# Will this change to a Trainium2 kernel pass its check?

The kernel runs 3 model parts in a row (tinystar, lstm, stablelm) on the 8 cores of one Trainium2 chip. It is written with Tile and Bass and kept as a source tree under src/, which a build step joins into one file. The check builds it, runs it in the instruction-level simulator with the race detector on, and compares the outputs with a reference. The source before the change passes.

## The change

~~~diff
--- a/src/common/norm.py
+++ b/src/common/norm.py
@@ -1,18 +1,17 @@
 from src.common.types import P, Act, Alu
-def stats(s, c, chunks, p, eps):
-    nc = s.lanes.nc
+def stats(s, chunks, p, eps):
     for i, x in enumerate(chunks):
-        s.dve.mark(nc.vector.bn_stats(p.st[:, i, :], x))
-    finish_stats(s, c, p, eps)
-def finish_stats(s, c, p, eps):
+        s.dve.mark(s.lanes.nc.vector.bn_stats(p.st[:, i, :], x))
+    finish_stats(s, p, eps)
+def finish_stats(s, p, eps):
     nc = s.lanes.nc
     s.dve.wait_self()
     s.dve.mark(nc.vector.bn_aggr(p.mv[:], p.st[:]))
     s.dve.wait_self()
-    n = s.dve.mark(nc.vector.tensor_scalar(p.rstd[:], p.mv[:, 1:2], eps, None, Alu.add))
-    s.pool.wait(s.dve, n)
-    n = s.pool.mark(nc.gpsimd.tensor_tensor(p.rstd[:], p.rstd[:], c.minus_half[:], Alu.pow))
-    s.dve.wait(s.pool, n)
+    s.dve.mark(nc.vector.tensor_scalar(p.rstd[:], p.mv[:, 1:2], eps, None, Alu.add))
+    s.done(s.dve, p.st, p.mv, p.rstd)
+def power(lanes, c, p):
+    lanes.nc.gpsimd.tensor_tensor(p.rstd[:], p.rstd[:], c.minus_half[:], Alu.pow)
 def centre(s, out, x, p):
     return s.dve.mark(s.lanes.nc.vector.tensor_scalar(out, x, p.mv[:, 0:1], p.rstd[:, 0:1], Alu.subtract, Alu.mult))
 def turn(s, c, bank, ps, tiles, ready):
--- a/src/duet.py
+++ b/src/duet.py
@@ -1,3 +1,4 @@
+from src.common import norm
 from src.common.order import Section
 from src.lstm import cell, project, start, steps
 from src.stablelm import attend, heads, load, output
@@ -26,10 +27,11 @@
         return lambda s: project.pair(s, self.arena, self.c, self.ls, i, 7)
     def first_rows(self, s):
         project.first_rows(s, self.arena, self.c, self.ls, 6)
-    def normed(self, s):
-        ready = heads.statistics(s, self.c, self.sl)
-        heads.turned(s, self.arena, self.c, self.sl, ready)
+    def statistics(self, s):
+        heads.statistics(s, self.sl)
         load.own_input(s, self.c, self.sl, self.own[4])
+    def turned(self, s):
+        heads.turned(s, self.arena, self.c, self.sl)
     def qkv(self, part):
         return lambda s: heads.project(s, self.arena, self.c, self.sl, part)
     def spread(self, s):
@@ -40,8 +42,8 @@
             (self.second_drive, self.own_inputs(0), self.turn(2), self.by_step(2), self.by_step(3), self.pump(1)),
             (self.own_inputs(1), self.drive(1, range(4)), self.turn(2), self.pump(1)),
             (self.project(0), self.first_rows, self.turn(2), self.by_step(4), self.pump(1)),
-            (self.by_step(5), self.own_inputs(2), self.drive(2, range(4)), self.turn(2), self.pump(1)),
-            (self.normed, self.by_step(6), self.turn(2), self.pump(1)),
+            (self.by_step(5), self.own_inputs(2), self.drive(2, range(4)), self.statistics, self.turn(2), self.pump(1)),
+            (self.turned, self.by_step(6), self.turn(2), self.pump(1)),
             (self.by_step(7), self.own_inputs(3), self.drive(3, range(4)), self.qkv(0), self.pump(1)),
             (self.qkv(1), self.project(1), self.turn(1), self.pump(1)),
             (self.spread, self.project(2), self.turn(2), self.pump(1)),
@@ -56,14 +58,19 @@
             steps.run(lanes, arena, c, ls, n, self.exchange, pieces)
             if n == 2:
                 self.exchange.gather(sl.x[:], ls.first[:])
+            if n == 3:
+                norm.power(lanes, c, sl)
+            if n == 5:
+                lanes.nc.gpsimd.memset(sl.qx[:], 0.0)
         with Section(lanes, "last_rows") as s:
             self.keys.turn(s, 32 - self.keys.next)
             self.stream.pump(s, len(self.stream.loads) - self.stream.sent)
             self.project(3)(s)
+        for px in sl.px:
+            lanes.nc.gpsimd.memset(px[:], 0.0)
         send_outputs()
         with Section(lanes, "decode") as s:
             d = attend.Decode(s, arena, c, sl)
-            d.prepare()
             for g in range(4):
                 d.scores(g)
             for g in range(4):
--- a/src/schedule.py
+++ b/src/schedule.py
@@ -21,7 +21,7 @@
     keys = stablelm_load.cache(sl.keys, ins["stablelm_k_past"])
     values = stablelm_load.cache(sl.values, ins["stablelm_v_past"])
     w_q, w_k, w_v, w_o = stablelm_load.weights(ins, sl)
-    return [*first, *second[:3], *keys[:2], *second[3:], *lstm_load.loads(ins, c, ls), w_q, w_k, w_v, *keys[2:], *values[:4],
+    return [*first, *second[:3], *keys[:2], *second[3:9], w_q, w_k, *second[9:], w_v, *lstm_load.loads(ins, c, ls), *keys[2:], *values[:4],
             w_o, *values[4:]]
 def run(tc, ins, outs):
     nc = tc.nc
--- a/src/stablelm/attend.py
+++ b/src/stablelm/attend.py
@@ -5,13 +5,6 @@
     def __init__(self, s, arena, c, p):
         self.s, self.nc, self.arena, self.c, self.p = s, s.lanes.nc, arena, c, p
         self.scored, self.turned, self.weighed, self.spreads, self.mixed, self.taken = ({} for _ in range(6))
-    def prepare(self):
-        s, p = self.s, self.p
-        for px in p.px:
-            s.pool.wait_self()
-            s.pool.mark(self.nc.gpsimd.memset(px[:], 0.0))
-        self.cleared = s.pool.n
-        s.done(s.pool, *p.px)
     def scores(self, g):
         s, nc, p = self.s, self.nc, self.p
         ps = self.arena.bank(g)
@@ -56,7 +49,6 @@
         s.dve.mark(nc.vector.tensor_scalar(p.weights[:, g, :], p.weights[:, g, :], col(4), None, Alu.mult))
         s.dve.mark(nc.vector.tensor_tensor(col(5), col(2), col(4), Alu.mult))
         s.dve.wait_self()
-        s.dve.wait(s.pool, self.cleared)
         src = p.weights[:, g, :].rearrange("p (r s k) -> p r s k", r=2, s=2)
         out = p.px[g][:].rearrange("p b r (h s) -> p h r s b", s=2)
         for h in range(HEADS):
--- a/src/stablelm/heads.py
+++ b/src/stablelm/heads.py
@@ -1,14 +1,15 @@
 from src.common import norm
 from src.common.types import P, Act, Alu, Axis
 from src.stablelm.config import BATCH, E, EPS, GROUPS, HALF, HEADS, KT, OWN, PER, ROT
-def statistics(s, c, p):
+def halves(p):
     x = p.x[:].rearrange("b r n -> b (r n)")
-    norm.stats(s, c, [x[:, h * 512:(h + 1) * 512] for h in range(2)], p, EPS)
-    s.done(s.pool, p.rstd, c.minus_half)
-    ready = [norm.centre(s, p.xn[:, h * 512:(h + 1) * 512], x[:, h * 512:(h + 1) * 512], p) for h in range(2)]
-    s.done(s.dve, p.st, p.mv, p.rstd, p.xn, p.x)
-    return ready
-def turned(s, arena, c, p, ready):
+    return [x[:, h * 512:(h + 1) * 512] for h in range(2)]
+def statistics(s, p):
+    norm.stats(s, halves(p), p, EPS)
+    s.done(s.dve, p.x)
+def turned(s, arena, c, p):
+    ready = [norm.centre(s, p.xn[:, h * 512:(h + 1) * 512], x, p) for h, x in enumerate(halves(p))]
+    s.done(s.dve, p.mv, p.rstd, p.xn, p.x)
     for h, lane in enumerate((s.dve, s.act)):
         ps = arena.bank16(6 + h)
         n = norm.turn(s, c, 6 + h, ps, [p.xn[:, k * P:(k + 1) * P] for k in range(4 * h, 4 * h + 4)], ready[h])
@@ -72,8 +73,6 @@
     return k
 def spread(s, arena, c, p, ready):
     nc = s.lanes.nc
-    n = s.pool.mark(nc.gpsimd.memset(p.qx[:], 0.0))
-    s.done(s.pool, p.qx)
     s.pe.wait(s.act, ready)
     for u, (lane, do) in enumerate(((s.dve, nc.vector.tensor_copy), (s.act, nc.scalar.copy))):
         ps = arena.bank16(6 + u)
@@ -82,7 +81,6 @@
             last = nc.tensor.transpose(ps[:, i * P:(i + 1) * P], p.qd[:, 2 * u + i, :], c.ident[:])
         k = s.pe.mark(last)
         lane.wait(s.pe, k)
-        lane.wait(s.pool, n)
         src = ps[:, 0:2 * P].rearrange("p (h b) -> p h b", b=BATCH)
         out = p.qx[:].rearrange("p b (h s) -> p s h b", s=2)
         for t in range(2):
--- a/src/tinystar/attend.py
+++ b/src/tinystar/attend.py
@@ -1,45 +1,50 @@
 from src.common.order import Section
 from src.common.types import P, Act, Alu, Axis
 from src.tinystar.config import E, GROUPS, JT, PER, ROWS, upper
+PASS = (0, 2, 1, 3)
 class Attend:
     def __init__(self, s, arena, c, p, l):
         self.s, self.nc, self.arena, self.c, self.p, self.l = s, s.lanes.nc, arena, c, p, l
-        self.scored, self.topped, self.based, self.turned, self.weighed, self.mixed, self.ended = ({} for _ in range(7))
+        self.scored, self.topped, self.based, self.turned, self.weighed, self.mixed = ({} for _ in range(6))
+        self.rowed, self.inverted, self.ended = ({} for _ in range(3))
+        self.order = [(g, m) for g in range(GROUPS) for m in PASS]
         self.chunks = []
     def keys(self):
         s, nc, p, kvall = self.s, self.nc, self.p, self.p.kvall[self.l]
         by_tile = lambda rows: kvall[rows].rearrange("p r (j i) -> p j r i", i=16)
         out = lambda t, rows, j: t[rows, j:j + 4, :].rearrange("p j (r i) -> p j r i", i=16)
         low, high = slice(0, E), slice(E, P)
-        for j in (0, 4):
-            self.keyed = s.act.mark(nc.scalar.copy(out(p.kt, low, j), by_tile(low)[:, j:j + 4]))
-            n = s.pool.mark(nc.gpsimd.tensor_copy(out(p.vrow, high, j), by_tile(high)[:, j:j + 4]))
-        s.done(s.pool, p.vrow, kvall)
-        s.done(s.act, p.kt, kvall)
-        s.pe.wait(s.pool, n)
+        for t, rows in ((p.kt, low), (p.vrow, high)):
+            for j in (0, 4):
+                n = s.act.mark(nc.scalar.copy(out(t, rows, j), by_tile(rows)[:, j:j + 4]))
+            if t is p.kt:
+                self.keyed = n
+        s.done(s.act, p.kt, p.vrow, kvall)
+        s.pe.wait(s.act, n)
         ps = self.arena.bank16(7)
         for j in range(JT):
             last = nc.tensor.transpose(ps[:, j * E:(j + 1) * E], p.vrow[high, j, :], self.c.ident[high, high])
         n = s.pe.mark(last)
         s.act.wait(s.pe, n)
         self.valued = s.act.mark(nc.scalar.copy(p.vt[:, :, 0:E], ps[:, 0:JT * E].rearrange("p (j e) -> p j e", e=E)))
-    def score(self, g, m):
-        s, nc, p, n = self.s, self.nc, self.p, 4 * g + m
+    def score(self, n):
+        s, nc, p, (g, m) = self.s, self.nc, self.p, self.order[n]
         if n >= 2:
             s.pe.wait(s.dve, self.topped[n - 2])
         lhs = p.qt[0:E, g, m * P:(m + 1) * P]
         keys = p.kvall[self.l][0:E].rearrange("p r (j i) -> p j r i", i=16)
         nj = 2 * m + 2
         for b in range(0, nj, 4):
-            tiles = min(4, nj - b)
-            out, last = self.arena.bank(2 * (n % 2) + b // 4), b + 4 >= nj
+            tiles, last = min(4, nj - b), b + 4 >= nj
+            out = self.arena.bank(b // 4 if m > 1 else 2)
             nc.tensor.matmul(out[:, 0:tiles * P], lhsT=lhs, rhs=keys[:, b:b + tiles], start=True, stop=not last)
         self.scored[n] = s.pe.mark(nc.tensor.matmul(out[:, (tiles - 2) * P:tiles * P], lhsT=self.c.ident[:], rhs=p.mask[:], start=False, stop=True))
-    def top(self, g, m):
-        s, n = self.s, 4 * g + m
+    def top(self, n):
+        s, (g, m) = self.s, self.order[n]
         s.dve.wait(s.pe, self.scored[n])
-        ps = self.arena.bank(2 * (n % 2), 2)[:, 0:(2 * m + 2) * P]
-        self.topped[n] = s.dve.mark(self.nc.vector.reduce_max(self.p.top[:, n:n + 1], ps, axis=Axis.X, negate=True))
+        ps = self.arena.bank(0, 2) if m > 1 else self.arena.bank(2)
+        col = self.p.top[:, 4 * g + m:4 * g + m + 1]
+        self.topped[n] = s.dve.mark(self.nc.vector.reduce_max(col, ps[:, 0:(2 * m + 2) * P], axis=Axis.X, negate=True))
     def chunk(self):
         n = len(self.chunks)
         if n >= 2:
@@ -82,39 +87,66 @@
             if g >= 2:
                 s.pe.wait(s.dve, self.ended[g - 2])
         first = j // 2 * P
-        out = self.arena.bank(6 + g % 2)[:, first:]
+        out = self.arena.bank(6 + g % 2)[0:E + 1, first:]
         self.mixed[g, j] = s.pe.mark(self.nc.tensor.matmul(out, lhsT=p.vt[:, j, :], rhs=p.pt[n % 4][:, 0:512 - first], start=j == 0,
                                                            stop=j == JT - 1, skip_group_check=True))
-    def end(self, g):
+    def invert(self, g):
         s, nc, p = self.s, self.nc, self.p
-        ps, inv = self.arena.bank(6 + g % 2), p.inv[g % 2]
-        s.dve.wait(s.pe, self.mixed[g, JT - 1])
-        s.dve.mark(nc.vector.reciprocal(inv[:], ps[E:P, :]))
+        s.act.wait(s.pe, self.mixed[g, JT - 1])
+        n = s.act.mark(nc.scalar.copy(p.sums[E:E + 1, :], self.arena.bank(6 + g % 2)[E:E + 1, :]))
+        s.pe.wait(s.act, n)
+        if g:
+            s.pe.wait(s.dve, self.inverted[g - 1])
+        ps = self.arena.bank(3)[:, 0:4]
+        for m in range(4):
+            last = nc.tensor.matmul(ps[:, m:m + 1], lhsT=p.sums[E:E + 1, m * P:(m + 1) * P], rhs=p.one[E:E + 1, :], start=m == 0, stop=m == 3,
+                                    skip_group_check=True)
+        n = s.pe.mark(last)
+        s.dve.wait(s.pe, n)
+        self.inverted[g] = s.dve.mark(nc.vector.reciprocal(p.inv[:], ps))
+        if g:
+            s.dve.wait(s.pe, self.rowed[g - 1])
         s.dve.wait_self()
+        for m in range(4):
+            n = s.dve.mark(nc.vector.tensor_scalar(p.diag[:, m, :], self.c.ident[:], p.inv[:, m:m + 1], None, Alu.mult))
+        self.diagonal = n
+    def divide(self, g):
+        s, nc, p = self.s, self.nc, self.p
+        ps = self.arena.bank(6 + g % 2)
+        s.pe.wait(s.dve, self.diagonal)
+        for m in range(4):
+            last = nc.tensor.matmul(ps[E:P, m * P:(m + 1) * P], lhsT=p.ones[:], rhs=p.diag[:, m, :], start=m == 0, stop=m == 3, skip_group_check=True)
+        self.rowed[g] = s.pe.mark(last)
+        s.act.wait(s.pe, self.rowed[g])
+        if g:
+            s.act.wait(s.dve, self.ended[g - 1])
+        s.dve.wait(s.act, s.act.mark(nc.scalar.copy(p.wide[:], ps[E:P, :])))
         view = lambda t: t.rearrange("p (m h i) -> p h m i", h=PER, i=ROWS)
         heads = [upper(4 * g + h) for h in range(PER)]
         for u in sorted({u for u, _ in heads}):
             h0, n = [u for u, _ in heads].index(u), sum(v == u for v, _ in heads)
             k = heads[h0][1]
-            out = p.mix[u * E:(u + 1) * E, k:k + n, :].rearrange("p k (m i) -> p k m i", i=ROWS)
             for i in range(n):
-                self.ended[g] = s.dve.mark(nc.vector.tensor_tensor(out[:, i], view(ps[0:E, :])[:, h0 + i], view(inv[:])[:, h0 + i], Alu.mult))
+                out = p.mix[u * E:(u + 1) * E, k + i, :].rearrange("p (m i) -> p m i", i=ROWS)
+                s.dve.mark(nc.vector.tensor_tensor(out, view(ps[0:E, :])[:, h0 + i], view(p.wide[:])[:, h0 + i], Alu.mult))
+        self.ended[g] = s.dve.n
     def finish(self):
         s, p, (b01, b23, b45, b67) = self.s, self.p, self.arena.pairs
         s.done(s.pe, p.qt, p.kt, p.kvall[self.l], p.vrow, p.vt, p.top, p.mask, p.maskt, self.c.ident, *p.pt, b01, b23, b45, b67)
-        s.done(s.act, p.vt, *p.pt, b45, b67)
-        s.done(s.dve, p.qt, p.mix, p.top, *p.inv, b01, b23, b45, b67)
+        s.done(s.pe, p.sums, p.one, p.ones, p.diag)
+        s.done(s.act, p.vt, p.sums, p.wide, *p.pt, b45, b67)
+        s.done(s.dve, p.qt, p.mix, p.top, p.inv, p.diag, p.wide, b01, b23, b45, b67)
 def run(lanes, arena, c, p, l, stream, loads):
     with Section(lanes, f"attend{l}") as s:
         a = Attend(s, arena, c, p, l)
-        a.score(0, 0)
+        a.score(0)
         s.sp.wait(s.pe, a.scored[0])
         stream.pump(s, loads)
-        a.top(0, 0)
-        for m in range(1, 4):
-            a.score(0, m)
-            a.top(0, m)
-            if m == 1:
+        a.top(0)
+        for n in range(1, 4):
+            a.score(n)
+            a.top(n)
+            if n == 1:
                 a.keys()
         a.base(0)
         for g in range(GROUPS):
@@ -123,12 +155,17 @@
                 a.weigh(g, j)
                 if j:
                     a.mix(g, j - 1)
+                if j == 1 and g:
+                    a.invert(g - 1)
+                if j == 3 and g:
+                    a.divide(g - 1)
                 if j % 2 and g + 1 < GROUPS:
-                    a.score(g + 1, j // 2)
-                    a.top(g + 1, j // 2)
+                    a.score(4 * (g + 1) + j // 2)
+                    a.top(4 * (g + 1) + j // 2)
             if g + 1 < GROUPS:
                 a.base(g + 1)
             a.mix(g, JT - 1)
-            a.end(g)
+        a.invert(GROUPS - 1)
+        a.divide(GROUPS - 1)
         a.finish()
 
--- a/src/tinystar/ffn.py
+++ b/src/tinystar/ffn.py
@@ -42,16 +42,18 @@
     return groups
 def run(lanes, arena, c, p, l, stream, loads):
     pairs = arena.pairs
-    with Section(lanes, f"ffn{l}") as s:
+    with Section(lanes, f"out{l}") as s:
         w_o = p.slots.take()
         residual(s, arena, c, p, l, p.mix, [w_o], 0, lambda k: None)
         p.slots.free(s, w_o)
-        s.done(s.pe, p.mix)
         stream.pump(s, loads[0])
-        norm.finish_stats(s, c, p, EPS)
+        norm.finish_stats(s, p, EPS)
+        s.done(s.pe, p.mix, p.rows[l], c.ones, pairs[1])
+        s.done(s.dve, pairs[1], *p.x)
+    norm.power(lanes, c, p)
+    with Section(lanes, f"ffn{l}") as s:
         tiles = normed(s, arena, c, p, l, G_M, B_M)
         s.done(s.dve, p.mv, p.xn)
-        s.done(s.pool, p.rstd, c.minus_half)
         ups = [p.slots.take() for _ in range(4)]
         groups = up(s, arena, p, l, ups, tiles)
         s.done(s.pe, p.ht, p.xn, pairs[0], pairs[2], pairs[3])
@@ -63,5 +65,6 @@
         residual(s, arena, c, p, l, p.hid, downs, D, lambda k: s.pe.wait(s.act, groups[k // 4]))
         p.slots.free(s, *downs)
         s.done(s.pe, p.hid, p.rows[l], pairs[1], c.ident, c.ones)
-        s.done(s.dve, p.st, p.rstd, p.ht, p.vec[l], pairs[1], pairs[3], *p.x)
+        norm.finish_stats(s, p, EPS)
+        s.done(s.dve, p.ht, p.vec[l], pairs[1], pairs[3], *p.x)
 
--- a/src/tinystar/layers.py
+++ b/src/tinystar/layers.py
@@ -1,12 +1,14 @@
 from src.tinystar import attend, ffn, project, start
 from src.tinystar.config import LAYERS
 def run(lanes, arena, c, p, stream, exchange, ins):
-    start.run(lanes, arena, c, p, stream, ins)
+    gap, vectors = start.run(lanes, arena, c, p, stream, ins)
     for l in range(LAYERS):
         project.run(lanes, arena, c, p, l)
         exchange.gather(p.kvall[l][:], p.kv[:])
         if l == 0:
+            start.later(lanes, arena, c, p, ins, gap, vectors)
+        attend.run(lanes, arena, c, p, l, stream, (7, 8)[l])
+        if l == 0:
             start.second_vectors(lanes, arena, c, p)
-        attend.run(lanes, arena, c, p, l, stream, (7, 6)[l])
-        ffn.run(lanes, arena, c, p, l, stream, ((1, 4, 2), (1, 1, 13))[l])
+        ffn.run(lanes, arena, c, p, l, stream, ((1, 4, 2), (1, 2, 8))[l])
 
--- a/src/tinystar/plan.py
+++ b/src/tinystar/plan.py
@@ -16,13 +16,18 @@
         self.kt = act.take("ts_kt", [E + 1, JT, P], BF16)
         self.kv = act.take("ts_kv", [P, P], BF16)
         self.vrow = act.take("ts_vrow", [P, JT, P], BF16)
-        self.vt = act.take("ts_vt", [P, JT, P], BF16)
+        self.vt = act.take("ts_vt", [P, JT, E + 1], BF16)
         self.st = act.take("ts_st", [P, 2, 6], F32)
         self.mv = act.take("ts_mv", [P, 2], F32)
         self.rstd = act.take("ts_rstd", [P, 1], F32)
         self.top = act.take("ts_top", [P, 12], BF16)
         self.pt = [act.take(f"ts_pt{i}", [P, 512], BF16) for i in range(4)]
-        self.inv = [act.take(f"ts_inv{i}", [E, 512], F32) for i in range(2)]
+        self.sums = act.take("ts_sums", [E + 1, 512], F32)
+        self.one = act.take("ts_one", [E + 1, 1], F32)
+        self.ones = act.take("ts_ones", [P, E], BF16)
+        self.inv = act.take("ts_inv", [P, 4], F32)
+        self.diag = act.take("ts_diag", [P, 4, P], BF16)
+        self.wide = act.take("ts_wide", [E, 512], F32)
         self.mix = act.take("ts_mix", [P, KT, P], BF16)
         self.hid = act.take("ts_hid", [P, FFN // P, P], BF16)
         const = arena.region("const", skip=2048)
--- a/src/tinystar/project.py
+++ b/src/tinystar/project.py
@@ -1,7 +1,7 @@
 from src.common import norm
 from src.common.order import Section
 from src.common.types import P, Act, Alu
-from src.tinystar.config import B_A, B_KV, B_Q, D, E, EPS, G_A, HALF, HEADS, KT, PER, ROWS, SCALE
+from src.tinystar.config import B_A, B_KV, B_Q, D, E, G_A, HALF, HEADS, KT, PER, ROWS, SCALE
 def normed(s, arena, c, p, l, gain, bias):
     vec = p.vec[l]
     ready = norm.centre(s, p.xn[:, 0:HALF], p.x[0][:], p)
@@ -48,14 +48,10 @@
     s.done(s.dve, p.qt, p.vec[l])
     s.done(s.act, p.qt, p.vec[l])
 def run(lanes, arena, c, p, l):
+    norm.power(lanes, c, p)
     with Section(lanes, f"project{l}") as s:
-        if l == 0:
-            norm.stats(s, c, [x[:] for x in p.x], p, EPS)
-        else:
-            norm.finish_stats(s, c, p, EPS)
         tiles = normed(s, arena, c, p, l, G_A, B_A)
-        s.done(s.dve, p.st, p.mv, p.xn, *p.x)
-        s.done(s.pool, p.rstd, c.minus_half)
+        s.done(s.dve, p.mv, p.xn, *p.x)
         keys_values(s, arena, p, l, tiles)
         s.done(s.pe, p.xn, c.ident)
         queries(s, arena, p, l, p.slots.take(), tiles)
--- a/src/tinystar/start.py
+++ b/src/tinystar/start.py
@@ -1,14 +1,18 @@
+from src.common import norm
 from src.common.order import Section
 from src.common.types import F32, P, Alu
 from src.tinystar import load
-from src.tinystar.config import E, HALF, LAYERS, NEG, ROWS
+from src.tinystar.config import E, EPS, HALF, LAYERS, NEG, ROWS
+def constants(nc, p, gap):
+    for g in range(P // ROWS):
+        nc.gpsimd.iota(gap[ROWS * g:ROWS * (g + 1), :], [[-128, 2], [-1, 8], [-8, 16]], base=0, channel_multiplier=8,
+                       allow_small_or_imprecise_dtypes=True)
+    nc.gpsimd.memset(p.vt[:, :, E:E + 1], 1.0)
+    nc.gpsimd.memset(p.one[E:E + 1, :], 1.0)
+    nc.gpsimd.memset(p.ones[:], 1.0)
+    nc.gpsimd.memset(p.kt[E:E + 1, :, :], 1.0)
 def masks(s, arena, c, p, gap):
     nc = s.lanes.nc
-    for g in range(P // ROWS):
-        s.pool.wait_self()
-        n = s.pool.mark(nc.gpsimd.iota(gap[ROWS * g:ROWS * (g + 1), :], [[-128, 2], [-1, 8], [-8, 16]], base=0, channel_multiplier=8,
-                                       allow_small_or_imprecise_dtypes=True))
-    s.dve.wait(s.pool, n)
     s.dve.mark(nc.vector.tensor_scalar(gap[:], gap[:], c.core[:, 0:1], 0.0, Alu.add, Alu.is_ge))
     s.dve.wait_self()
     n = s.dve.mark(nc.vector.tensor_scalar(p.mask[:], gap[:], 1.0, -NEG, Alu.subtract, Alu.mult))
@@ -19,7 +23,6 @@
     n = s.pe.mark(last)
     s.act.wait(s.pe, n)
     s.act.mark(nc.scalar.copy(p.maskt[:].rearrange("p j n -> p (j n)"), ps))
-    s.done(s.pool, gap)
     s.done(s.dve, gap, p.mask, c.core)
     s.done(s.act, p.maskt, arena.pairs[3])
     s.done(s.pe, arena.pairs[3])
@@ -34,16 +37,19 @@
         s.dve.wait(tokens, tokens.n)
         for h in range(2):
             s.dve.mark(nc.vector.tensor_copy(p.x[h][:], p.xn[:, h * HALF:(h + 1) * HALF]))
+        s.dve.wait_self()
+        norm.stats(s, [x[:] for x in p.x], p, EPS)
         s.done(s.dve, p.xn, *p.x)
+        load.vector_columns(s, arena, c, p, 0, 4, vectors[0])
+        s.done(s.pe, arena.pairs[2], c.ident)
+        s.done(s.dve, arena.pairs[2])
+    return gap, vectors
+def later(lanes, arena, c, p, ins, gap, vectors):
+    constants(lanes.nc, p, gap)
+    with Section(lanes, "masks") as s:
         masks(s, arena, c, p, gap)
-        load.vector_columns(s, arena, c, p, 0, 4, vectors[0])
-        for ones in (p.vt[:, :, E:P], p.kt[E:E + 1, :, :]):
-            s.pool.wait_self()
-            s.pool.mark(nc.gpsimd.memset(ones, 1.0))
-        s.done(s.pool, p.vt, p.kt)
         load.vectors(s, ins, p, 1, vectors[1])
-        s.done(s.pe, arena.pairs[2], p.mask, c.ident)
-        s.done(s.dve, arena.pairs[2])
+        s.done(s.pe, p.mask, c.ident)
 def second_vectors(lanes, arena, c, p):
     with Section(lanes, "vectors") as s:
         load.vector_columns(s, arena, c, p, 1, 5, Arrived())
~~~

## Review

The diff moves gpsimd memsets and norm.power out of Section blocks and removes s.done(s.pool, ...) lines. This grep asks where Section, done, take and pump are defined and where regions and sections are opened, over the whole of src/.

~~~text
$ grep -rnE '^class |def (done|take|region|bank|bank16|pump|free|gather|mark|wait|wait_self|__exit__|__enter__)\(|region\(|Section\(' src
src/duet.py:4:class Duet:
src/duet.py:11:    def pump(self, n):
src/duet.py:53:        with Section(lanes, "wait") as s:
src/duet.py:59:        with Section(lanes, "last_rows") as s:
src/duet.py:64:        with Section(lanes, "decode") as s:
src/tinystar/start.py:28:    gap = arena.region("act", skip=36 * 1024).take("gap", [P, 2 * P], F32)
src/tinystar/start.py:30:    with Section(lanes, "start") as s:
src/tinystar/start.py:48:    with Section(lanes, "vectors") as s:
src/tinystar/start.py:52:class Arrived:
src/tinystar/project.py:51:    with Section(lanes, f"project{l}") as s:
src/tinystar/plan.py:4:class Plan:
src/tinystar/plan.py:6:        act = arena.region("act")
src/tinystar/plan.py:10:        act = arena.region("act", skip=12 * 1024)
src/tinystar/plan.py:28:        const = arena.region("const", skip=2048)
src/tinystar/plan.py:35:        ring = arena.region("ring")
src/tinystar/ffn.py:45:    with Section(lanes, f"ffn{l}") as s:
src/tinystar/attend.py:4:class Attend:
src/tinystar/attend.py:108:    with Section(lanes, f"attend{l}") as s:
src/tinystar/out.py:4:class Out:
src/tinystar/out.py:9:    with Section(lanes, "round") as s:
src/schedule.py:40:        with Section(lanes, "sl_small") as s:
src/schedule.py:42:        with Section(lanes, "sl_columns") as s:
src/common/arena.py:12:class Region:
src/common/arena.py:15:    def take(self, name, shape, dtype):
src/common/arena.py:23:class Arena:
src/common/arena.py:31:    def region(self, name, skip=0):
src/common/arena.py:34:    def bank(self, i, n=1):
src/common/arena.py:37:    def bank16(self, i, n=1):
src/common/stream.py:2:class Load:
src/common/stream.py:5:class Slots:
src/common/stream.py:8:    def free(self, s, *tensors):
src/common/stream.py:20:    def take(self):
src/common/stream.py:23:class Stream:
src/common/stream.py:30:    def pump(self, s, n=1):
src/common/order.py:1:class Lane:
src/common/order.py:4:    def mark(self, inst, by=1):
src/common/order.py:8:    def wait(self, other, n):
src/common/order.py:12:    def wait_self(self):
src/common/order.py:14:class Lanes:
src/common/order.py:28:class Section:
(80 lines in all)
~~~

The grep located Section at src/common/order.py:28, Region at src/common/arena.py:12, Slots and Stream at src/common/stream.py:5 and 23, and gap at src/tinystar/start.py:28 in act with skip 36*1024. Which tiles of src/tinystar/plan.py, named there by the diff, lie at those act bytes?

~~~text
$ cat -n src/tinystar/plan.py | sed -n '1,60p'
1	from src.common.stream import Slots
2	from src.common.types import BF16, F32, P
3	from src.tinystar.config import B_Q, D, E, FFN, GROUPS, JT, KT, LAYERS, VECTORS
4	class Plan:
5	    def __init__(self, arena):
6	        act = arena.region("act")
7	        self.x = [act.take(f"ts_x{h}", [P, D // 2], F32) for h in range(2)]
8	        self.kvall = [act.take("ts_kvall0", [P, 8, P], BF16)]
9	        self.wkv = [act.take("ts_wkv0", [P, KT, P], BF16)]
10	        act = arena.region("act", skip=12 * 1024)
11	        self.kvall.append(act.take("ts_kvall1", [P, 8, P], BF16))
12	        self.wkv.append(act.take("ts_wkv1", [P, KT, P], BF16))
13	        self.xn = act.take("ts_xn", [P, D], BF16)
14	        self.ht = act.take("ts_ht", [P, KT, P], BF16)
15	        self.qt = act.take("ts_qt", [E + 1, GROUPS, 512], BF16)
16	        self.kt = act.take("ts_kt", [E + 1, JT, P], BF16)
17	        self.kv = act.take("ts_kv", [P, P], BF16)
18	        self.vrow = act.take("ts_vrow", [P, JT, P], BF16)
19	        self.vt = act.take("ts_vt", [P, JT, P], BF16)
20	        self.st = act.take("ts_st", [P, 2, 6], F32)
21	        self.mv = act.take("ts_mv", [P, 2], F32)
22	        self.rstd = act.take("ts_rstd", [P, 1], F32)
23	        self.top = act.take("ts_top", [P, 12], BF16)
24	        self.pt = [act.take(f"ts_pt{i}", [P, 512], BF16) for i in range(4)]
25	        self.inv = [act.take(f"ts_inv{i}", [E, 512], F32) for i in range(2)]
26	        self.mix = act.take("ts_mix", [P, KT, P], BF16)
27	        self.hid = act.take("ts_hid", [P, FFN // P, P], BF16)
28	        const = arena.region("const", skip=2048)
29	        self.mask = const.take("ts_mask", [P, 2 * P], BF16)
30	        self.maskt = const.take("ts_maskt", [P, 2, P], BF16)
31	        self.rows = [const.take(f"ts_rows{l}", [1, 2 * D], BF16) for l in range(LAYERS)]
32	        self.vrows = [const.take(f"ts_vrows{l}", [VECTORS - B_Q, P], BF16) for l in range(LAYERS)]
33	        self.vec16 = [const.take(f"ts_vec16{l}", [P, B_Q], BF16) for l in range(LAYERS)]
34	        self.vec = [const.take(f"ts_vec{l}", [P, VECTORS], F32) for l in range(LAYERS)]
35	        ring = arena.region("ring")
36	        self.slots = Slots([ring.take(f"ts_w{i}", [P, 6, D], BF16) for i in range(7)])
~~~

Plan lines 10-27 showed ts_mix and its neighbours growing from act skip 12*1024, and gap comes from skip 36*1024. What alignment and overlap tracking does src/common/arena.py apply, from the class lines listed earlier?

~~~text
$ cat -n src/common/arena.py | sed -n '1,60p'
1	from src.common.types import BF16, F32, P, U8
2	KB = 1024
3	SIZES = {F32: 4, BF16: 2, U8: 1}
4	REGIONS = {
5	    "const": (0, 17 * KB),
6	    "act": (17 * KB, 47616),
7	    "ring": (17 * KB + 47616, 63 * KB),
8	    "raw": (80 * KB + 47616, 16 * KB),
9	    "keys": (96 * KB + 47616, 64 * KB),
10	}
11	END = 160 * KB + 47616
12	class Region:
13	    def __init__(self, arena, name, start, size):
14	        self.arena, self.name, self.at, self.end = arena, name, start, start + size
15	    def take(self, name, shape, dtype):
16	        size = SIZES[dtype]
17	        for n in shape[1:]:
18	            size *= n
19	        at = self.at
20	        self.at += -(-size // 32) * 32
21	        assert self.at <= self.end, f"{name} ends {self.at - self.end} bytes behind region {self.name}"
22	        return self.arena.place(name, shape, dtype, at)
23	class Arena:
24	    def __init__(self, nc):
25	        self.nc = nc
26	        self.base = -(-nc.sbuf_base // 32) * 32
27	        self.slab = nc.alloc_sbuf_tensor("arena", [P, END + 32], U8)
28	        self.pairs = [nc.alloc_psum_tensor(f"banks{2 * i}{2 * i + 1}", [P, 1024], F32) for i in range(4)]
29	    def place(self, name, shape, dtype, at):
30	        return self.nc.alloc_sbuf_tensor_at(name, list(shape), dtype, offset=self.base + at)
31	    def region(self, name, skip=0):
32	        start, size = REGIONS[name]
33	        return Region(self, name, start + skip, size - skip)
34	    def bank(self, i, n=1):
35	        first = i % 2 * 512
36	        return self.pairs[i // 2][:, first:first + 512 * n]
37	    def bank16(self, i, n=1):
38	        return self.bank(i, n).bitcast(BF16)
~~~

The same class listing placed Lane, Lanes and Section in src/common/order.py, and the diff removes pool marks and moves gpsimd work outside Section blocks. How do Section entry, exit and done order raw instructions against instructions issued outside a Section?

~~~text
$ cat -n src/common/order.py | sed -n '1,80p'
1	class Lane:
2	    def __init__(self, engine, sem):
3	        self.engine, self.sem, self.n, self.seen = engine, sem, 0, {}
4	    def mark(self, inst, by=1):
5	        inst.then_inc(self.sem, by)
6	        self.n += by
7	        return self.n
8	    def wait(self, other, n):
9	        if n > self.seen.get(other, 0):
10	            self.engine.wait_ge(other.sem, n)
11	            self.seen[other] = n
12	    def wait_self(self):
13	        self.wait(self, self.n)
14	class Lanes:
15	    def __init__(self, tc):
16	        nc = tc.nc
17	        self.tc, self.nc = tc, nc
18	        self.pe = Lane(nc.tensor, tc.alloc_semaphore("lane_pe"))
19	        self.act = Lane(nc.scalar, tc.alloc_semaphore("lane_act"))
20	        self.dve = Lane(nc.vector, tc.alloc_semaphore("lane_dve"))
21	        self.pool = Lane(nc.gpsimd, tc.alloc_semaphore("lane_pool"))
22	        self.sp = Lane(nc.sync, None)
23	        self.dmas = []
24	    def dma(self, name):
25	        lane = Lane(None, self.tc.alloc_semaphore(name))
26	        self.dmas.append(lane)
27	        return lane
28	class Section:
29	    def __init__(self, lanes, name):
30	        self.lanes, self.name, self.keys, self.credits, self.arrivals = lanes, name, {}, {}, {}
31	        self.pe, self.act, self.dve, self.pool, self.sp = lanes.pe, lanes.act, lanes.dve, lanes.pool, lanes.sp
32	    def _all(self):
33	        return [self.pe, self.act, self.dve, self.pool, self.sp, *self.lanes.dmas]
34	    def __enter__(self):
35	        for lane in self._all():
36	            lane.n, lane.seen = 0, {}
37	        self.guard = self.lanes.tc.tile_critical(name=self.name, done=self.keys)
38	        self.guard.__enter__()
39	        return self
40	    def done(self, lane, *tensors, at=None):
41	        self.keys.setdefault((lane.sem, lane.n if at is None else at), []).extend(t[:] for t in tensors)
42	    def give(self, what, lane, n=None):
43	        self.credits.setdefault(what, []).append((lane, lane.n if n is None else n))
44	    def claim(self, lane, *what):
45	        for one in what:
46	            for other, n in self.credits.pop(one, ()):
47	                lane.wait(other, n)
48	    def arrived(self, lane, tensor):
49	        if tensor.name in self.arrivals:
50	            lane.wait(*self.arrivals[tensor.name])
51	    def load(self, lane, out, in_, *tensors, engine=None):
52	        n = lane.mark((engine or self.lanes.nc.sync).dma_start(out=out, in_=in_), 16)
53	        if tensors:
54	            self.done(lane, *tensors)
55	        return n
56	    def __exit__(self, *args):
57	        if args[0] is None:
58	            for lane in self._all():
59	                if lane.n:
60	                    self.keys.setdefault((lane.sem, lane.n), [])
61	        return self.guard.__exit__(*args)
~~~

Arena lines 15-30 showed 32-byte rounding and raw alloc_sbuf_tensor_at places; order.py lines 34-61 showed Section passing done keys to tile_critical with lane counts reset. Which docs lines say what tile_critical does with done tensors, undeclared tensors, entry waits and semaphore resets?

~~~text
$ grep -rnE tile_critical docs
(library or docs, not printed)
~~~

The docs grep pointed to docs/trainium-docs/programming-models/02-tile.md lines 86-140 for the critical section rules and done keys. Do those lines say what an instruction after the section waits for on a listed tile, and how raw places that overlap are tracked?

~~~text
$ cat -n docs/trainium-docs/programming-models/02-tile.md | sed -n '80,158p'
(library or docs, not printed)
~~~

Lines 145-158 showed that later code depending on a body's use of a tile listed in done waits for the listed value, and that alloc_sbuf_tensor_at placements on shared bytes under different names count as aliases. Plan line 36 puts Slots on ring, and the diff reorders loads and changes pump counts. How do Slots and Stream in src/common/stream.py gate a load on a freed slot?

~~~text
$ cat -n src/common/stream.py | sed -n '1,50p'
1	RING = 10
2	class Load:
3	    def __init__(self, tensor, *copies):
4	        self.tensor, self.copies = tensor, copies
5	class Slots:
6	    def __init__(self, tensors):
7	        self.tensors, self.put, self.got = tensors, 0, 0
8	    def free(self, s, *tensors):
9	        s.done(s.pe, *tensors)
10	        for t in tensors:
11	            s.give(t.name, s.pe)
12	    def load(self, view):
13	        self.put += 1
14	        t = self.tensors[(self.put - 1) % len(self.tensors)]
15	        return Load(t, (t[:], view))
16	    def halves(self, low, high):
17	        load = self.load(low)
18	        half = load.tensor.shape[0] // 2
19	        return Load(load.tensor, (load.tensor[0:half], low), (load.tensor[half:], high))
20	    def take(self):
21	        self.got += 1
22	        return self.tensors[(self.got - 1) % len(self.tensors)]
23	class Stream:
24	    def __init__(self, lanes):
25	        self.lanes = lanes
26	        self.rings = [lanes.dma(f"ring{i}") for i in range(RING)]
27	        self.loads, self.sent = [], 0
28	    def add(self, loads):
29	        self.loads += loads
30	    def pump(self, s, n=1):
31	        for load in self.loads[self.sent:self.sent + n]:
32	            lane = self.rings[self.sent % RING]
33	            s.sp.wait(lane, lane.n)
34	            s.claim(s.sp, load.tensor.name)
35	            for out, in_ in load.copies:
36	                s.load(lane, out, in_)
37	            s.done(lane, load.tensor)
38	            s.arrivals[load.tensor.name] = (lane, lane.n)
39	            self.sent += 1
~~~

The diff moves w_q and w_k ahead of second[9:], moves the qx memset out of spread and the px memsets out of decode, and moves sl statistics. The neighbour of src/tinystar/plan.py for stablelm should show regions; where do its weights, qx, px, rstd and x lie?

~~~text
$ cat -n src/stablelm/plan.py | sed -n '1,60p'
1	from src.common.types import BF16, F32, P
2	from src.stablelm.config import BATCH, CHUNK, GROUPS, HALF, HEADS, KT, OWN, PER, ROT, RUN
3	KB = 1024
4	VALUES = (("ring", 18 * KB), ("ring", 27 * KB), ("ring", 36 * KB), ("ring", 45 * KB), ("raw", 0), ("raw", 8 * KB), ("ring", 54 * KB), ("ring", 0))
5	class Plan:
6	    def __init__(self, arena):
7	        const = arena.region("const", skip=14 * KB + 512)
8	        self.rows = const.take("sl_rows", [2 * KT, P], BF16)
9	        self.vec = const.take("sl_vec", [P, 2 * KT], F32)
10	        self.bias = const.take("sl_bias", [1, 3 * OWN], BF16)
11	        self.cs16 = const.take("sl_cs16", [P, 4, ROT], BF16)
12	        self.cs = const.take("sl_cs", [P, 4, ROT], F32)
13	        self.stack = const.take("sl_stack", [P, OWN // HEADS], BF16)
14	        self.place = const.take("sl_place", [P, PER], F32)
15	        self.quarter = const.take("sl_quarter", [P, GROUPS], F32)
16	        raw = arena.region("raw")
17	        self.w = [raw.take(f"sl_w{n}", [P, KT, OWN], BF16) for n in "qk"]
18	        self.w.append(arena.region("ring", skip=54 * KB).take("sl_wv", [P, KT, OWN], BF16))
19	        self.w_o = arena.region("ring", skip=9 * KB).take("sl_w_o", [P, KT, OWN], BF16)
20	        keys = arena.region("keys")
21	        self.keys = [keys.take(f"sl_k{i}", [P, CHUNK, RUN], BF16) for i in range(BATCH // CHUNK)]
22	        self.values = [arena.region(name, skip=skip).take(f"sl_v{i}", [P, CHUNK, RUN], BF16) for i, (name, skip) in enumerate(VALUES)]
23	        early = arena.region("act")
24	        self.x = early.take("sl_x", [P, 8, P], BF16)
25	        self.xown = early.take("sl_xown", [P, OWN], BF16)
26	        self.st = early.take("sl_st", [P, 2, 6], F32)
27	        self.mv = early.take("sl_mv", [P, 2], F32)
28	        self.rstd = early.take("sl_rstd", [P, 1], F32)
29	        self.stat = early.take("sl_stat", [P, 8, GROUPS], F32)
30	        early = arena.region("act", skip=3 * KB)
31	        self.qkv = early.take("sl_qkv", [P, 3 * OWN], F32)
32	        self.rot = early.take("sl_rot", [P, 2, 8 * 2 * ROT], F32)
33	        self.qd = early.take("sl_qd", [P, HEADS, P], BF16)
34	        self.qx = early.take("sl_qx", [P, BATCH, 8], BF16)
35	        self.xn = arena.region("act", skip=43904).take("sl_xn", [P, HALF], BF16)
36	        late = arena.region("act", skip=12 * KB)
37	        self.turned = late.take("sl_turned", [P, GROUPS, P], F32)
38	        self.weights = late.take("sl_weights", [P, GROUPS, P], BF16)
39	        self.px = [late.take(f"sl_px{g}", [P, PER, 2, 8], BF16) for g in range(GROUPS)]
40	        self.y2all = late.take("sl_y2all", [P, 8, OWN], BF16)
41	        self.ht = arena.region("act", skip=26112).take("sl_ht", [P, KT, P], BF16)
42	        late = arena.region("act", skip=26112)
43	        self.m1 = late.take("sl_m1", [P, HEADS, P], BF16)
44	        self.mix32 = late.take("sl_mix32", [P, OWN], F32)
45	        self.mixb = late.take("sl_mixb", [P, OWN], BF16)
46	        self.mixt = [late.take(f"sl_mixt{i}", [P, 2, P // 2], BF16) for i in range(2)]
47	        self.y2 = late.take("sl_y2", [P, OWN], BF16)
48	        self.conv = late.take("sl_conv", [P, 2, P], F32)
49	        self.mixall = late.take("sl_mixall", [P, 8, 2, P], BF16)
~~~

The diff splits the section of src/tinystar/ffn.py and changes the loads tuples in src/tinystar/layers.py, so the order of slot takes, frees and pumps decides what second[9:] meets. In what order does this file take and free slots, and which tiles does each done list name?

~~~text
$ cat -n src/tinystar/ffn.py | sed -n '1,70p'
1	from src.common import norm
2	from src.common.order import Section
3	from src.common.types import P, Act, Alu
4	from src.tinystar.config import B_M, B_UP, D, EPS, FFN, G_M, HALF, KT
5	from src.tinystar.project import normed
6	UP_BANKS = (4, 5, 0, 1, 4, 5)
7	def residual(s, arena, c, p, l, lhs, weights, row, ready):
8	    nc, n = s.lanes.nc, 6 * len(weights)
9	    for h in range(2):
10	        cols, out = slice(h * HALF, (h + 1) * HALF), arena.bank(2 + h)[:, 0:HALF]
11	        for k in range(n):
12	            ready(k)
13	            s.arrived(s.pe, weights[k // 6])
14	            nc.tensor.matmul(out, lhsT=lhs[:, k, :], rhs=weights[k // 6][:, k % 6, cols], start=k == 0, stop=False)
15	        bias = p.rows[l][:, row + cols.start:row + cols.stop]
16	        m = s.pe.mark(nc.tensor.matmul(out, lhsT=c.ones[:, 0:P], rhs=bias, start=False, stop=True))
17	        s.dve.wait(s.pe, m)
18	        s.dve.mark(nc.vector.tensor_tensor(p.x[h][:], p.x[h][:], out, Alu.add))
19	        s.dve.wait_self()
20	        s.dve.mark(nc.vector.bn_stats(p.st[:, h, :], p.x[h][:]))
21	def up(s, arena, p, l, weights, tiles):
22	    nc, groups = s.lanes.nc, []
23	    for g, bank in enumerate(UP_BANKS):
24	        if g >= 4:
25	            s.pe.wait(s.act, groups[g - 4])
26	        for i in range(4):
27	            t = 4 * g + i
28	            w = weights[t // 6][:, :, t % 6::6]
29	            for k in range(KT):
30	                s.pe.wait(*tiles[k])
31	                last = nc.tensor.matmul(arena.bank(bank)[:, i * P:(i + 1) * P], lhsT=w[:, k, :], rhs=p.ht[:, k, :], start=k == 0, stop=k == KT - 1)
32	            if i == 3 or t % 6 == 5:
33	                n = s.pe.mark(last)
34	            if t % 6 == 5:
35	                p.slots.free(s, weights[t // 6])
36	        s.act.wait(s.pe, n)
37	        for i in range(4):
38	            t = 4 * g + i
39	            n = s.act.mark(nc.scalar.activation(p.hid[:, t, :], arena.bank(bank)[:, i * P:(i + 1) * P], Act.Gelu_apprx_tanh,
40	                                                bias=p.vec[l][:, B_UP + t:B_UP + t + 1]))
41	        groups.append(n)
42	    return groups
43	def run(lanes, arena, c, p, l, stream, loads):
44	    pairs = arena.pairs
45	    with Section(lanes, f"ffn{l}") as s:
46	        w_o = p.slots.take()
47	        residual(s, arena, c, p, l, p.mix, [w_o], 0, lambda k: None)
48	        p.slots.free(s, w_o)
49	        s.done(s.pe, p.mix)
50	        stream.pump(s, loads[0])
51	        norm.finish_stats(s, c, p, EPS)
52	        tiles = normed(s, arena, c, p, l, G_M, B_M)
53	        s.done(s.dve, p.mv, p.xn)
54	        s.done(s.pool, p.rstd, c.minus_half)
55	        ups = [p.slots.take() for _ in range(4)]
56	        groups = up(s, arena, p, l, ups, tiles)
57	        s.done(s.pe, p.ht, p.xn, pairs[0], pairs[2], pairs[3])
58	        s.done(s.act, p.ht, p.hid, p.vec[l], pairs[0], pairs[2], pairs[3])
59	        stream.pump(s, loads[1])
60	        s.sp.wait(s.pe, s.pe.n)
61	        stream.pump(s, loads[2])
62	        downs = [p.slots.take() for _ in range(4)]
63	        residual(s, arena, c, p, l, p.hid, downs, D, lambda k: s.pe.wait(s.act, groups[k // 4]))
64	        p.slots.free(s, *downs)
65	        s.done(s.pe, p.hid, p.rows[l], pairs[1], c.ident, c.ones)
66	        s.done(s.dve, p.st, p.rstd, p.ht, p.vec[l], pairs[1], pairs[3], *p.x)
~~~

The diff hunk in src/schedule.py reorders the list of tinystar, stablelm and lstm loads. What are those lists, and in what order do the parts run?

~~~text
$ cat -n src/schedule.py | sed -n '1,70p'
1	from src.common.arena import Arena
2	from src.common.consts import Consts
3	from src.common.exchange import Exchange
4	from src.common.order import Lanes, Section
5	from src.common.stream import Stream
6	from src.common.types import BF16, P
7	from src.duet import Duet
8	from src.lstm import load as lstm_load
9	from src.lstm.config import SEQS, STEPS
10	from src.lstm.plan import Plan as LstmPlan
11	from src.stablelm import load as stablelm_load
12	from src.stablelm.keys import Keys
13	from src.stablelm.plan import Plan as StablelmPlan
14	from src.tinystar import layers as tinystar
15	from src.tinystar import load as tinystar_load
16	from src.tinystar.config import D
17	from src.tinystar.plan import Plan as TinystarPlan
18	SENDS = 2 + STEPS + STEPS + 1 + 2 + 2 + 1
19	def all_loads(ins, c, ts, ls, sl):
20	    first, second = tinystar_load.loads(ins, ts, 0), tinystar_load.loads(ins, ts, 1)
21	    keys = stablelm_load.cache(sl.keys, ins["stablelm_k_past"])
22	    values = stablelm_load.cache(sl.values, ins["stablelm_v_past"])
23	    w_q, w_k, w_v, w_o = stablelm_load.weights(ins, sl)
24	    return [*first, *second[:3], *keys[:2], *second[3:], *lstm_load.loads(ins, c, ls), w_q, w_k, w_v, *keys[2:], *values[:4],
25	            w_o, *values[4:]]
26	def run(tc, ins, outs):
27	    nc = tc.nc
28	    arena, lanes = Arena(nc), Lanes(tc)
29	    ts, ls, sl = TinystarPlan(arena), LstmPlan(arena), StablelmPlan(arena)
30	    y0all = nc.dram_tensor("y0all", [P, 8, D], BF16)
31	    y1all = nc.dram_tensor("y1all", [SEQS, 8, STEPS * P], BF16)
32	    c = Consts(lanes, arena)
33	    stream = Stream(lanes)
34	    stream.add(all_loads(ins, c, ts, ls, sl))
35	    keys = Keys(lanes, arena, c, sl)
36	    buffers = [*(t[:] for t in (*ts.kvall, *ls.xt, *ls.state, sl.x, sl.mixall, sl.y2all)), y0all[:, :, :], y1all[:, :, :]]
37	    vectors = lanes.dma("sl_vectors")
38	    with Exchange(tc, SENDS, buffers) as exchange:
39	        tinystar.run(lanes, arena, c, ts, stream, exchange, ins)
40	        with Section(lanes, "sl_small") as s:
41	            stablelm_load.small(s, ins, sl, vectors)
42	        with Section(lanes, "sl_columns") as s:
43	            stablelm_load.columns(s, arena, c, sl, 4)
44	        def send_outputs():
45	            exchange.gather(y0all[:, :, :], ls.y0[:])
46	            exchange.gather(y1all[:, :, :], ls.y1[:].rearrange("b s u -> b (s u)"))
47	            nc.sync.dma_start(out=outs[0].rearrange("(i c) d -> i c d", c=8), in_=y0all[:, :, :])
48	            for n in range(STEPS):
49	                rows = outs[1][n * SEQS:(n + 1) * SEQS, :].rearrange("b (r u) -> b r u", u=P)
50	                nc.sync.dma_start(out=rows, in_=y1all[:, :, n * P:(n + 1) * P])
51	        Duet(lanes, arena, c, ls, sl, keys, stream, exchange).run(ts.x, send_outputs)
52	    nc.sync.dma_start(out=outs[2][:, :], in_=sl.y2all[:].rearrange("b r n -> b (r n)"))
~~~

Hazards: A, claim (stream.py:34) uses names, so sl_wv at ring 54 KB finds no credit given as ts_w6. B, w_q, w_k over raw. C, gap at 36 KB beside ts_wide. D, out-section done lists. E, power outside sections. F, sl_px, sl_qx clears. G, PSUM banks in divide. For A, what does tinystar_load.loads return per layer, imported at schedule.py:15?

~~~text
$ cat -n src/tinystar/load.py | sed -n '1,60p'
1	import concourse.bass as bass
2	from src.common.stream import Load
3	from src.common.types import P, Alu
4	from src.tinystar.config import B_A, B_KV, B_M, B_Q, B_UP, D, E, G_A, G_M, HEADS, KT, SCALE
5	def first(s, ins, c, p, lane):
6	    view = ins["tinystar_x"].rearrange("(i c) d -> i c d", c=8)[:, bass.ds(c.pid, 1), :]
7	    return s.load(lane, p.xn[:], view.rearrange("i c d -> i (c d)"), p.xn)
8	def key_value_weights(ins, p, l):
9	    view = lambda name: ins[name][l, :, :].rearrange("(p k) n -> p k n", k=KT)
10	    return Load(p.wkv[l], (p.wkv[l][:, :, 0:E], view("tinystar_w_k")), (p.wkv[l][:, :, E:P], view("tinystar_w_v")))
11	def vectors(s, ins, p, l, lane):
12	    act = s.lanes.nc.scalar
13	    load = lambda out, in_: s.load(lane, out, in_, engine=act)
14	    for at, name in ((G_A, "g_a"), (B_A, "b_a"), (G_M, "g_m"), (B_M, "b_m")):
15	        load(p.vec16[l][:, at:at + KT], ins["tinystar_" + name][l, :].rearrange("(p k) -> p k", k=KT))
16	    load(p.vec16[l][:, B_UP:B_Q].rearrange("p (b k) -> p b k", k=KT), ins["tinystar_b_up"][l, :].rearrange("(b p k) -> p b k", p=P, k=KT))
17	    heads = ins["tinystar_b_q"][l, :].rearrange("(h e) -> h e", e=E)
18	    for h, name in enumerate(("b_k", "b_v")):
19	        cols = slice(h * E, (h + 1) * E)
20	        load(p.vrows[l][0:HEADS, cols], heads)
21	        load(p.vrows[l][HEADS:HEADS + 1, cols], ins["tinystar_" + name][l:l + 1, :])
22	    for h, name in enumerate(("b_o", "b_down")):
23	        load(p.rows[l][0:1, h * D:(h + 1) * D], ins["tinystar_" + name][l:l + 1, :])
24	    s.done(lane, p.vrows[l], p.rows[l], p.vec16[l])
25	def vector_columns(s, arena, c, p, l, bank, lane):
26	    nc = s.lanes.nc
27	    n = HEADS + 1
28	    ps = arena.bank16(bank)[:, 0:n]
29	    s.pe.wait(lane, lane.n)
30	    k = s.pe.mark(nc.tensor.transpose(ps, p.vrows[l][:], c.ident[0:n, 0:n]))
31	    s.done(s.pe, p.vrows[l])
32	    s.dve.wait(lane, lane.n)
33	    s.dve.mark(nc.vector.tensor_copy(p.vec[l][:, 0:B_Q], p.vec16[l][:]))
34	    s.dve.wait(s.pe, k)
35	    s.dve.mark(nc.vector.tensor_scalar(p.vec[l][:, B_Q:B_KV], ps[:, 0:HEADS], SCALE, None, Alu.mult))
36	    s.dve.mark(nc.vector.tensor_copy(p.vec[l][:, B_KV:B_KV + 1], ps[:, HEADS:n]))
37	    s.done(s.dve, p.vec[l], p.vec16[l])
38	def blocks(ins, p, l):
39	    view = lambda name: ins[name][l, :, :].rearrange("(p k) n -> p k n", k=KT)
40	    up = view("tinystar_w_up")
41	    down = ins["tinystar_w_down"][l, :, :].rearrange("(b p k) n -> b p k n", p=P, k=KT)
42	    w_o = ins["tinystar_w_o"][l, :, :].rearrange("(u k e) n -> u e k n", u=2, e=E)
43	    loads = [p.slots.load(view("tinystar_w_q")), p.slots.halves(w_o[0], w_o[1])]
44	    return loads + [p.slots.load(up[:, :, b * D:(b + 1) * D]) for b in range(4)] + [p.slots.load(down[b]) for b in range(4)]
45	def loads(ins, p, l):
46	    return [key_value_weights(ins, p, l), *blocks(ins, p, l)]
~~~

Lines 45-46 with 42-44 give eleven loads per layer: the key-value load, w_q, w_o, four up, four down. So second[9] and second[10] are layer 1's last two down blocks. The diff's src/tinystar/start.py hunk stands ahead of attend0: how many loads does it pump, and does gap's section list it as done?

~~~text
$ cat -n src/tinystar/start.py | sed -n '1,60p'
1	from src.common.order import Section
2	from src.common.types import F32, P, Alu
3	from src.tinystar import load
4	from src.tinystar.config import E, HALF, LAYERS, NEG, ROWS
5	def masks(s, arena, c, p, gap):
6	    nc = s.lanes.nc
7	    for g in range(P // ROWS):
8	        s.pool.wait_self()
9	        n = s.pool.mark(nc.gpsimd.iota(gap[ROWS * g:ROWS * (g + 1), :], [[-128, 2], [-1, 8], [-8, 16]], base=0, channel_multiplier=8,
10	                                       allow_small_or_imprecise_dtypes=True))
11	    s.dve.wait(s.pool, n)
12	    s.dve.mark(nc.vector.tensor_scalar(gap[:], gap[:], c.core[:, 0:1], 0.0, Alu.add, Alu.is_ge))
13	    s.dve.wait_self()
14	    n = s.dve.mark(nc.vector.tensor_scalar(p.mask[:], gap[:], 1.0, -NEG, Alu.subtract, Alu.mult))
15	    s.pe.wait(s.dve, n)
16	    ps = arena.bank16(6)[:, 0:2 * P]
17	    for j in range(2):
18	        last = nc.tensor.transpose(ps[:, j * P:(j + 1) * P], p.mask[:, j * P:(j + 1) * P], c.ident[:])
19	    n = s.pe.mark(last)
20	    s.act.wait(s.pe, n)
21	    s.act.mark(nc.scalar.copy(p.maskt[:].rearrange("p j n -> p (j n)"), ps))
22	    s.done(s.pool, gap)
23	    s.done(s.dve, gap, p.mask, c.core)
24	    s.done(s.act, p.maskt, arena.pairs[3])
25	    s.done(s.pe, arena.pairs[3])
26	def run(lanes, arena, c, p, stream, ins):
27	    nc = lanes.nc
28	    gap = arena.region("act", skip=36 * 1024).take("gap", [P, 2 * P], F32)
29	    tokens, vectors = lanes.dma("tokens"), [lanes.dma(f"vectors{l}") for l in range(LAYERS)]
30	    with Section(lanes, "start") as s:
31	        load.first(s, ins, c, p, tokens)
32	        stream.pump(s, 2)
33	        load.vectors(s, ins, p, 0, vectors[0])
34	        s.dve.wait(tokens, tokens.n)
35	        for h in range(2):
36	            s.dve.mark(nc.vector.tensor_copy(p.x[h][:], p.xn[:, h * HALF:(h + 1) * HALF]))
37	        s.done(s.dve, p.xn, *p.x)
38	        masks(s, arena, c, p, gap)
39	        load.vector_columns(s, arena, c, p, 0, 4, vectors[0])
40	        for ones in (p.vt[:, :, E:P], p.kt[E:E + 1, :, :]):
41	            s.pool.wait_self()
42	            s.pool.mark(nc.gpsimd.memset(ones, 1.0))
43	        s.done(s.pool, p.vt, p.kt)
44	        load.vectors(s, ins, p, 1, vectors[1])
45	        s.done(s.pe, arena.pairs[2], p.mask, c.ident)
46	        s.done(s.dve, arena.pairs[2])
47	def second_vectors(lanes, arena, c, p):
48	    with Section(lanes, "vectors") as s:
49	        load.vector_columns(s, arena, c, p, 1, 5, Arrived())
50	        s.done(s.pe, arena.pairs[2], c.ident)
51	        s.done(s.dve, arena.pairs[2])
52	class Arrived:
53	    n = 0
~~~

start.py:32 pumps two loads and line 23 lists gap as done on dve. Indices then run 2+7+1+4+2=16, +8=24, +1=25, so the two loads of ffn1's loads[1] are indices 25 and 26: second[10] and w_v. Hazard A stays unguarded in these lines. Does the check on the changed kernel report a race on ts_w6 against sl_wv?

## Verdict

1. The change puts w_q, w_k after second[3:9], w_v after second[9:], and changes pump counts.
2. Layers have eleven loads (load.py:42-46). Sixteen are sent before attend1, which now sends second[3:9], w_q, w_k; out1 sends second[9]; ffn1's loads[1]=2 sends second[10] and w_v.
3. Before, attend1 sent six and loads[0], loads[1] one each, so w_v could come no earlier than loads[2], behind s.sp.wait(s.pe, s.pe.n) (ffn.py:60).
4. Now w_v precedes that wait. Layer 1's up blocks are ring loads 12-15 (from zero), in slots 5, 6, 0, 1. second[10], ring load 19, claims ts_w5, freed after t=5. sl_wv starts at ring 54 KB (stablelm/plan.py:18), which is slot 6 if a slot is 9 KB (D likely 768): ups[1], read for t=6..11 (ffn.py:28-31).
5. claim goes by name (stream.py:34): no credit is called sl_wv, and its ring lane 26%10=6 has count 0. Between two instructions of one section's body Tile puts no wait (02-tile.md:118), so the kernel has to order these two. The DMA can overwrite ts_w6 while PE reads it. This weighs most and fires: data race.
6. gap likely overlaps ts_wide, but start.py:23 lists gap as done, so Tile orders it. norm.power and the clears run outside sections, where code that depends on an earlier body's use of a listed tile waits for the listed value. Still open, weighed lower: other users of raw under w_q, w_k; the new done lists; sl_qx, sl_px clears; PSUM start in divide.

Forecast: data race.

## The check

~~~text
tile_stack_tinystar_lstm_stablelm.py: 32 modules, 1438 lines
E   concourse.bass_interp.WorkerRaceCondition: Worker process crashed during simulation: 1 (exit code 1), 2 (exit code 1), 3 (exit code 1), 4 (exit code 1), 5 (exit code 1), 6 (exit code 1), 7 (exit code 1), 8 (exit code 1)
E   Worker 1 raised bass_rust.RaceCondition: Single-core race (core 0)
E   WRITE(timed_kernel/sl_wv_188) without proper synchronization with prior op READ(timed_kernel/ts_w6_139) which is PE instruction #663, but this WRITE is only synchronized with PE instructions through #662. The current op is SDMA packets on HWDGE queue of SP (qSPDynamicHW) engines 0,1,2,3,4,5,6,7,8,9,10,11,12,13,14,15 (#32 on engine 0).
E   Prior Instruction I-1685 :  PE Matmult wait:S[ring7]>=32 out=[dt.float32@banks45_set+768:[[1024, 128], [1, 128]]] in=[dt.bfloat16@timed_kernel/ts_ht_101_set:[[768, 128], [1, 128]], dt.bfloat16@timed_kernel/ts_w6_139_set:[[4608, 128], [6, 128]]] start_tensor_calc=True stop_tensor_calc=False tile_size=(128, 128) tile_position=(0, 0)  layer=timed_kernel
E   Current Instruction I-1822 :  SP DMACopy wait:S[ring7]>=32 out=[dt.bfloat16@timed_kernel/sl_wv_188_set:[[4096, 128], [256, 16], [1, 256]]] in=[dt.bfloat16@stablelm_w_v_set:[[1024, 32], [32768, 16], [1, 1024]]] queue=qSPDynamicHW mode=Copy oob_is_err=True cce_op=AluOpType.bypass single_packet=False dst_dge_shape=(262144, 4, 512, 16, 1048576, 32, 0, 1) ant_dge_precooked=False  update:S[ring6]+=16 layer=timed_kernel
E   Prior READ AP: PhysicalAccessPattern(ap=[[4608, 128], [6, 128]], offset=0, dtype=dt.bfloat16, dynamic_ap_info=None, memref='timed_kernel/ts_w6_139', memsetref='timed_kernel/ts_w6_139_set', shape_register=None, bass_ap=None)
E   Current WRITE AP: PhysicalAccessPattern(ap=[[16384, 32], [256, 16], [4096, 4], [1, 256]], offset=0, dtype=dt.bfloat16, dynamic_ap_info=None, memref='timed_kernel/sl_wv_188', memsetref='timed_kernel/sl_wv_188_set', shape_register=None, bass_ap=None)
E   Shadow view of prior READ:795
E   Shadow view of current WRITE:918
E   Prior Instruction Traceback:
E     File "test_sim_stack_tinystar_lstm_stablelm.py", line 1161, in test_tile_stack_tinystar_lstm_stablelm
E       _rtest()
E     File "test_sim_stack_tinystar_lstm_stablelm.py", line 867, in test_tile_stack_tinystar_lstm_stablelm
E       _ret = tile_stack_tinystar_lstm_stablelm_kernel(tc, ins, outs)
E     File "src/main.py:9, in tile_stack_tinystar_lstm_stablelm_kernel
E       schedule__run(tc, ins, outs)
E     File "src/schedule.py:39, in schedule__run
E       tinystar_layers__run(lanes, arena, c, ts, stream, exchange, ins)
E     File "src/tinystar/layers.py:13, in tinystar_layers__run
E       tinystar_ffn__run(lanes, arena, c, p, l, stream, ((1, 4, 2), (1, 2, 8))[l])
E     File "src/tinystar/ffn.py:58, in tinystar_ffn__run
E       groups = tinystar_ffn__up(s, arena, p, l, ups, tiles)
E     File "src/tinystar/ffn.py:31, in tinystar_ffn__up
E       last = nc.tensor.matmul(arena.bank(bank)[:, i * common_types__P:(i + 1) * common_types__P], lhsT=w[:, k, :], rhs=p.ht[:, k, :], start=k == 0, stop=k == tinystar_config__KT - 1)
E   Current Instruction Traceback:
E     File "test_sim_stack_tinystar_lstm_stablelm.py", line 1161, in test_tile_stack_tinystar_lstm_stablelm
E       _rtest()
E     File "test_sim_stack_tinystar_lstm_stablelm.py", line 867, in test_tile_stack_tinystar_lstm_stablelm
E       _ret = tile_stack_tinystar_lstm_stablelm_kernel(tc, ins, outs)
E     File "src/main.py:9, in tile_stack_tinystar_lstm_stablelm_kernel
E       schedule__run(tc, ins, outs)
E     File "src/schedule.py:39, in schedule__run
E       tinystar_layers__run(lanes, arena, c, ts, stream, exchange, ins)
E     File "src/tinystar/layers.py:13, in tinystar_layers__run
E       tinystar_ffn__run(lanes, arena, c, p, l, stream, ((1, 4, 2), (1, 2, 8))[l])
E     File "src/tinystar/ffn.py:61, in tinystar_ffn__run
E       stream.pump(s, loads[1])
E     File "src/common/stream.py:36, in pump
E       s.load(lane, out, in_)
E     File "src/common/order.py:52, in load
E       n = lane.mark((engine or self.lanes.nc.sync).dma_start(out=out, in_=in_), 16)
E   caused by RuntimeError: in instruction I-1822: OpDebugInfo(OpDebugInfoData { op_name: None, tensorizer_id: None, filename: Some("tile_stack_tinystar_lstm_stablelm.py"), lineno: Some(101), bass_funcname: Some("common_order__Section.load"), kernel_name: Some("test_tile_stack_tinystar_lstm_stablelm:timed_kernel"), 
E   (The other workers' errors are in this exception's `raised`, and on stderr.)
1 failed
~~~

## Finding the cause

The check did report the race: READ of ts_w6 at ffn.py:31 against WRITE of sl_wv from the pump at ffn.py:61. Moving w_v into loads[2] would put it behind the wait before that pump. Does a count of loads elsewhere in src/, in pumps or in lstm loads, depend on how loads[1] and loads[2] split?

~~~text
$ grep -rnE 'stream\.pump\(|loads\[|\(1, 2, 8\)|Load\(|\.sent|region\("(ring|raw)"|s\.sp\.wait' src
src/duet.py:13:        return lambda s: self.stream.pump(s, n)
src/duet.py:23:            s.sp.wait(s.dve, s.dve.n)
src/duet.py:67:            self.stream.pump(s, len(self.stream.loads) - self.stream.sent)
src/tinystar/layers.py:13:        ffn.run(lanes, arena, c, p, l, stream, ((1, 4, 2), (1, 2, 8))[l])
src/tinystar/start.py:35:        stream.pump(s, 2)
src/tinystar/plan.py:40:        ring = arena.region("ring")
src/tinystar/ffn.py:49:        stream.pump(s, loads[0])
src/tinystar/ffn.py:61:        stream.pump(s, loads[1])
src/tinystar/ffn.py:62:        s.sp.wait(s.pe, s.pe.n)
src/tinystar/ffn.py:63:        stream.pump(s, loads[2])
src/tinystar/attend.py:143:        s.sp.wait(s.pe, a.scored[0])
src/tinystar/attend.py:144:        stream.pump(s, loads)
src/tinystar/load.py:10:    return Load(p.wkv[l], (p.wkv[l][:, :, 0:E], view("tinystar_w_k")), (p.wkv[l][:, :, E:P], view("tinystar_w_v")))
src/common/stream.py:15:        return Load(t, (t[:], view))
src/common/stream.py:19:        return Load(load.tensor, (load.tensor[0:half], low), (load.tensor[half:], high))
src/common/stream.py:27:        self.loads, self.sent = [], 0
src/common/stream.py:31:        for load in self.loads[self.sent:self.sent + n]:
src/common/stream.py:32:            lane = self.rings[self.sent % RING]
src/common/stream.py:33:            s.sp.wait(lane, lane.n)
src/common/stream.py:39:            self.sent += 1
src/common/consts.py:12:        scratch = arena.region("ring")
src/common/consts.py:19:            s.sp.wait(s.pool, n)
src/lstm/plan.py:24:        self.w_in = arena.region("ring").take("ls_w_in", [P, KT, 4 * P], BF16)
src/lstm/plan.py:25:        self.w_back = arena.region("ring", skip=9 * 1024).take("ls_w_back", [P, KT, 4 * P], BF16)
src/lstm/plan.py:26:        self.h0 = [arena.region("ring", skip=(8 + 9 * i) * 1024).take(f"ls_h0{i}", [SEQS, HID // 2], BF16) for i in range(2)]
src/lstm/plan.py:27:        late = arena.region("ring", skip=62 * 1024)
src/lstm/steps.py:21:        s.sp.wait(s.pe, first)
src/lstm/load.py:7:    return Load(w, *((w[:, :, q * P:(q + 1) * P], view[:, g, bass.ds(pid, 1), :, :].rearrange("p c k u -> p (c k) u")) for q, g in enumerate(GATES)))
src/lstm/load.py:12:    b_in = Load(p.b_in, *((p.b_in[:, q * P:(q + 1) * P], bias[:, g, bass.ds(c.pid, 1), :].rearrange("o c u -> o (c u)")) for q, g in enumerate(GATES)))
src/lstm/load.py:16:    h0 = [Load(t, (t[:], ins["lstm_h0"][:, i * HID // 2:(i + 1) * HID // 2])) for i, t in enumerate(p.h0)]
src/lstm/load.py:17:    return [gate_columns(c.pid, p.w_back, ins["lstm_w_back"]), gate_columns(c.pid, p.w_in, ins["lstm_w_in"]), *h0, Load(p.c0, (p.c0[:], c0)),
src/lstm/load.py:18:            b_in, Load(p.b_row, (p.b_row[:], b_row)), Load(p.w_own, (p.w_own[:], w_own))]
src/stablelm/plan.py:16:        raw = arena.region("raw")
src/stablelm/plan.py:18:        self.w.append(arena.region("ring", skip=54 * KB).take("sl_wv", [P, KT, OWN], BF16))
src/stablelm/plan.py:19:        self.w_o = arena.region("ring", skip=9 * KB).take("sl_w_o", [P, KT, OWN], BF16)
src/stablelm/load.py:35:    return [Load(t, (t[:], chunk(i))) for i, t in enumerate(tensors)]
src/stablelm/load.py:38:    return [Load(t, (t[:], view(name))) for t, name in zip((*p.w, p.w_o), "qkvo")]
~~~

The lines show the split only at layers.py:13 and ffn.py:61-63, and lstm/load.py:17-18 returns eight loads, which still end at loads[2]. The patch moves w_v from loads[1] to loads[2] and keeps the sum of loads[1] and loads[2] at ten.

The message names a WRITE of sl_wv by an SP DMA (ffn.py:61, pump of loads[1]) against a READ of ts_w6 by the PE matmul at ffn.py:31. Slot 6 of the ring holds ups[1] of layer 1, and sl_wv starts at ring 54 KB (stablelm/plan.py:18) on the same bytes. With loads[1]=2 at layers.py:13, the pump sends second[10], which claims ts_w5 by name, and then w_v, whose name sl_wv has no credit (stream.py:34), so SP's wait on PE covers the reads of ups[0] but not those of ups[1]. The wait for the whole of up stands after it, at ffn.py:62. The changed tuple (1, 2, 8), with w_v moved directly behind second[9:] in all_loads, set it off.

~~~diff
--- a/src/tinystar/layers.py
+++ b/src/tinystar/layers.py
@@ -10,5 +10,5 @@
         attend.run(lanes, arena, c, p, l, stream, (7, 8)[l])
         if l == 0:
             start.second_vectors(lanes, arena, c, p)
-        ffn.run(lanes, arena, c, p, l, stream, ((1, 4, 2), (1, 2, 8))[l])
+        ffn.run(lanes, arena, c, p, l, stream, ((1, 4, 2), (1, 1, 9))[l])
 
~~~

The race between sl_wv and ts_w6 should go, because w_v then follows the SP wait at ffn.py:62, and the eight lstm loads still leave in the same pump. The check likely passes, although the clears of sl_px and sl_qx and the PSUM starts in divide were not closed by lines read.

~~~text
tile_stack_tinystar_lstm_stablelm.py: 32 modules, 1438 lines
Relative error of output 0 in the simulator: 4.693e-03
Relative error of output 1 in the simulator: 4.932e-03
Relative error of output 2 in the simulator: 6.082e-03
1 passed
~~~

## Why

In layer 1's ffn section, w_v's new place in src/schedule.py and the tuple (1, 2, 8) in src/tinystar/layers.py made the pump of loads[1] send w_v after second[10]. Tile sl_wv shares ring bytes with ts_w6, the second up block, which the matmul at src/tinystar/ffn.py:31 reads. Stream.pump claims credits by tensor name, and the credit for those bytes was named ts_w6, so sl_wv's claim added no wait on PE. The RaceCondition says so: the WRITE of sl_wv was synchronized with PE only through #662, the READ of ts_w6 was #663. With the tuple alone set to (1, 1, 9), w_v followed SP's wait on PE at ffn.py:62, and the check passed.

Where w_v's load stood behind SP's wait for the PE count after up, the check passed; where it stood ahead, it raced.

Read before the verdict: src/tinystar/plan.py:1-60, src/common/arena.py:1-60, src/common/order.py:1-80, docs/trainium-docs/programming-models/02-tile.md:80-158, src/common/stream.py:1-50, src/stablelm/plan.py:1-60, src/tinystar/ffn.py:1-70, src/schedule.py:1-70, src/tinystar/load.py:1-60, src/tinystar/start.py:1-60.
